# Will this change to a Trainium2 kernel pass its check?

The kernel runs 3 model parts in a row (vitl, musicgen, llama1b) on the 8 cores of one Trainium2 chip. It is written with Tile and Bass and kept as a source tree under src/, which a build step joins into one file. The check builds it, runs it in the instruction-level simulator with the race detector on, and compares the outputs with a reference. The source before the change passes.

## The change

~~~diff
--- a/src/schedule.py
+++ b/src/schedule.py
@@ -127,7 +127,7 @@
     mg_prepare.scale(k, m, "wk", "g_a", range(4))
     consts.fill(k, 3, 3, v.wo[:, 0:512])
     out[0].sums()
-    k.stream.some(4, "load_w2", behind=[first.recv[1]], depth=3)
+    k.stream.some(2, "load_w2", behind=[first.recv[1]], depth=3)
     consts.fill(k, 2, 3, v.wo[:, 0:512])
     out[0].scales()
     consts.fill(k, 2, 3, v.wo[:, 0:512])
@@ -167,7 +167,7 @@
     mg_prepare.scale(k, m, "cq", "g_c")
     merging.some(3, 0)
     own[0].sums()
-    k.stream.some(5, "load_w3", behind=[first.recv[1]], depth=3)
+    k.stream.some(2, "load_w3", behind=[first.recv[1]], depth=3)
     consts.fill(k, 2, 3)
     own[0].scales()
     consts.fill(k, 2, 3)
@@ -196,21 +196,21 @@
     cross[0].open()
     cross[0].sums()
     fold.products(k, "mg_fold_m", mg_prepare.products(m, "mlp"), 3)
-    k.stream.some(4, "load_w4", behind=[first.recv[1]], depth=3)
+    k.stream.some(2, "load_w4", behind=[first.recv[1]], depth=3)
     cross[0].scales()
     fold.biases(k, "mg_fold_m_out", mg_prepare.products(m, "mlp"), 3)
     cross[0].normalize()
     cross[0].leave()
     x.normed(first)
+    mg_prepare.scale(k, m, "up", "g_m", range(5))
     mg_attn.divide(k, m, 1)
     mg_attn.turn(k, m, 1)
     mg_attn.weigh(k, m, 1)
     mg_attn.project(k, m, 1)
     x.scatter_half(second)
-    mg_prepare.scale(k, m, "up", "g_m")
+    mg_prepare.scale(k, m, "up", "g_m", range(5, 8))
     cross[0].low()
     consts.preload(k, F.Gelu_apprx_tanh)
-    merging.some(3, 0)
     mg_mlp.up(k, m, 0)
     k.stream.some(9, "load_c5", behind=[first.hT])
     seen()
@@ -228,9 +228,9 @@
     result.sums()
     llama_rows.leave(k, l)
     x.gather(4, l.odd, l.xT)
+    merging.some(len(merging.units), 0)
     mg_cross.query(k, m, 1)
     mg_cross.peaks(k, m, 1)
-    merging.some(len(merging.units), 0)
     mg_cross.divide(k, m, 1)
     mg_cross.turn(k, m, 1)
     mg_cross.weigh(k, m, 1)
~~~

## Review

The diff reorders calls in src/schedule.py: shorter k.stream.some counts, mg_prepare.scale for "up" split and its first five tiles moved earlier, one merging.some call dropped and another moved up. Around the first two hunks: what calls stand between the changed lines?

~~~text
$ cat -n src/schedule.py | sed -n '100,179p'
100	    own[0].leave()
101	    x.normed(first)
102	    vitl_attn.project(k, v, 1)
103	    x.scatter_half(second)
104	    own[0].low()
105	    mg_prepare.source_flip(k, m)
106	    vitl_mlp.scale(k, v)
107	    consts.preload(k, F.Sigmoid)
108	    fold.products(k, "mg_fold", mg_prepare.products(m, "attn"), 3)
109	    fold.biases(k, "mg_fold_out", mg_prepare.products(m, "attn"), 3)
110	    mg_prepare.source(k, m)
111	    own[1].open()
112	    consts.fill(k, 8, 2, v.wo[:, 0:512])
113	    vitl_mlp.up(k, v, 0)
114	    k.stream.some(7, "load_c2", behind=[first.hT])
115	    own[1].sums()
116	    vitl_mlp.down(k, v, 0, (0,))
117	    mg_prepare.scale(k, m, "wq", "g_a", range(4))
118	    vitl_mlp.down(k, v, 0, (1,))
119	    x.scatter_half(first)
120	    own[1].scales()
121	    own[1].normalize()
122	    own[1].leave()
123	    x.normed(second)
124	    mg_prepare.scale(k, m, "wq", "g_a", range(4, 8))
125	    own[1].low()
126	    out[0].open()
127	    mg_prepare.scale(k, m, "wk", "g_a", range(4))
128	    consts.fill(k, 3, 3, v.wo[:, 0:512])
129	    out[0].sums()
130	    k.stream.some(4, "load_w2", behind=[first.recv[1]], depth=3)
131	    consts.fill(k, 2, 3, v.wo[:, 0:512])
132	    out[0].scales()
133	    consts.fill(k, 2, 3, v.wo[:, 0:512])
134	    out[0].normalize()
135	    out[0].leave()
136	    x.normed(first)
137	    mg_prepare.scale(k, m, "wk", "g_a", range(4, 8))
138	    vitl_mlp.up(k, v, 1)
139	    fold.products(k, "mg_fold_c", mg_prepare.products(m, "cross"), 3)
140	    mg_prepare.scale(k, m, "wv", "g_a")
141	    fold.biases(k, "mg_fold_c_out", mg_prepare.products(m, "cross"), 3)
142	    consts.preload(k, F.Exp)
143	    consts.fill(k, 3, 3, v.wo[:, 0:512])
144	    return out[1]
145	def musicgen(k, v, m, l, merging, out):
146	    x, (first, second) = k.x, k.half
147	    own = [mg_own.attention(k, h, v.y[h]) for h in (0, 1)]
148	    cross = [mg_own.cross(k, h) for h in (0, 1)]
149	    result = mg_own.result(k, 0)
150	    mg_attn.heads(k, m, 0)
151	    k.stream.some(7, "load_c3", behind=[first.hT])
152	    k.pool_after(first.hT)
153	    seen = x.gather_rows(6, v.y[0], first.rows, 24, hold=True)
154	    mg_attn.peaks(k, m, 0)
155	    vitl_mlp.down_pe(k, v, 1, (0,))
156	    mg_attn.divide(k, m, 0)
157	    mg_attn.turn(k, m, 0)
158	    vitl_mlp.down_out(k, v, 1, (0,))
159	    mg_attn.weigh(k, m, 0)
160	    mg_attn.project(k, m, 0)
161	    vitl_mlp.down_pe(k, v, 1, (1,))
162	    x.scatter_half(first)
163	    vitl_mlp.down_out(k, v, 1, (1,))
164	    x.scatter_half(second)
165	    out.open()
166	    own[0].open()
167	    mg_prepare.scale(k, m, "cq", "g_c")
168	    merging.some(3, 0)
169	    own[0].sums()
170	    k.stream.some(5, "load_w3", behind=[first.recv[1]], depth=3)
171	    consts.fill(k, 2, 3)
172	    own[0].scales()
173	    consts.fill(k, 2, 3)
174	    own[0].normalize()
175	    own[0].leave()
176	    x.normed(first)
177	    out.sums()
178	    own[0].low()
179	    merging.some(3, 0)
~~~

The lines show the order around the first two hunks, with merging passed in as a parameter of musicgen; where k.stream and merging are built was not shown. Lines 180 to 259 of src/schedule.py, around the third and fourth hunks: what follows the moved calls?

~~~text
$ cat -n src/schedule.py | sed -n '180,259p'
180	    out.scales()
181	    merging.some(2, 0)
182	    out.normalize()
183	    out.leave()
184	    x.normed(second)
185	    mg_cross.query(k, m, 0)
186	    k.stream.some(7, "load_c4", behind=[first.hT])
187	    mg_cross.peaks(k, m, 0)
188	    merging.some(2, 1)
189	    mg_cross.divide(k, m, 0)
190	    mg_cross.turn(k, m, 0)
191	    mg_cross.weigh(k, m, 0)
192	    mg_cross.project(k, m, 0)
193	    mg_attn.heads(k, m, 1)
194	    x.scatter_half(first)
195	    mg_attn.peaks(k, m, 1)
196	    cross[0].open()
197	    cross[0].sums()
198	    fold.products(k, "mg_fold_m", mg_prepare.products(m, "mlp"), 3)
199	    k.stream.some(4, "load_w4", behind=[first.recv[1]], depth=3)
200	    cross[0].scales()
201	    fold.biases(k, "mg_fold_m_out", mg_prepare.products(m, "mlp"), 3)
202	    cross[0].normalize()
203	    cross[0].leave()
204	    x.normed(first)
205	    mg_attn.divide(k, m, 1)
206	    mg_attn.turn(k, m, 1)
207	    mg_attn.weigh(k, m, 1)
208	    mg_attn.project(k, m, 1)
209	    x.scatter_half(second)
210	    mg_prepare.scale(k, m, "up", "g_m")
211	    cross[0].low()
212	    consts.preload(k, F.Gelu_apprx_tanh)
213	    merging.some(3, 0)
214	    mg_mlp.up(k, m, 0)
215	    k.stream.some(9, "load_c5", behind=[first.hT])
216	    seen()
217	    mg_mlp.down(k, m, 0)
218	    x.scatter_half(first)
219	    own[1].open()
220	    own[1].sums()
221	    own[1].scales()
222	    own[1].normalize()
223	    own[1].leave()
224	    x.normed(second)
225	    own[1].low()
226	    result.open()
227	    consts.preload(k, F.Exp)
228	    result.sums()
229	    llama_rows.leave(k, l)
230	    x.gather(4, l.odd, l.xT)
231	    mg_cross.query(k, m, 1)
232	    mg_cross.peaks(k, m, 1)
233	    merging.some(len(merging.units), 0)
234	    mg_cross.divide(k, m, 1)
235	    mg_cross.turn(k, m, 1)
236	    mg_cross.weigh(k, m, 1)
237	    llama_rows.gain(k, l)
238	    mg_cross.project(k, m, 1)
239	    x.scatter_half(second)
240	def llama1b(k, v, m, l, merging, outs):
241	    x, (first, second) = k.x, k.half
242	    cross, result = mg_own.cross(k, 1), mg_own.result(k, 1)
243	    llama_gate.gate(k, l, 0)
244	    k.stream.some(len(k.stream.parts), "load_last", behind=[l.xT], depth=4)
245	    store_half(k, outs[0], 0, first.rows)
246	    llama_rows.root(k, l)
247	    consts.preload(k, F.Silu)
248	    cross.open()
249	    llama_gate.gate(k, l, 1)
250	    llama_rows.scale(k, l)
251	    llama_gate.gate(k, l, 2)
252	    llama_gate.hidden(k, l, 0)
253	    cross.sums()
254	    llama_gate.gate(k, l, 3)
255	    llama_gate.hidden(k, l, 1)
256	    cross.scales()
257	    llama_gate.hidden(k, l, 2)
258	    llama_gate.hidden(k, l, 3)
259	    cross.normalize()
~~~

Lines 213 and 233 are the merging.some calls the diff moves or drops, and line 244 streams every remaining part with depth 4; the place where merging is built was not in those lines. Where in src/ are merging, the stream class, its some method and the parts list defined?

~~~text
$ grep -rnE 'merging|stream|def some|\.units|\.parts' src
src/vitl/plan.py:3:from src.common.stream import behind_own
src/musicgen/plan.py:2:from src.common.stream import behind_own
src/schedule.py:6:from src.common.stream import LARGE, Stream
src/schedule.py:33:    k.stream = Stream(k)
src/schedule.py:43:    merging = llama_merge.Merging(k, l)
src/schedule.py:45:    out = vitl(k, v, m, l, merging)
src/schedule.py:46:    musicgen(k, v, m, l, merging, out)
src/schedule.py:47:    llama1b(k, v, m, l, merging, outs)
src/schedule.py:56:    k.stream.plan([*mine, *theirs[:9]])
src/schedule.py:58:        k.stream.by_turns(both)
src/schedule.py:59:    k.stream.plan([*theirs[9:], *last[4:]])
src/schedule.py:60:    k.stream.some(3, "load_first")
src/schedule.py:73:    k.stream.some(12, "load_entry", behind=[second.hT])
src/schedule.py:75:def vitl(k, v, m, l, merging):
src/schedule.py:93:    k.stream.some(3, "load_w1", behind=[first.recv[1]], depth=3)
src/schedule.py:114:    k.stream.some(7, "load_c2", behind=[first.hT])
src/schedule.py:130:    k.stream.some(4, "load_w2", behind=[first.recv[1]], depth=3)
src/schedule.py:145:def musicgen(k, v, m, l, merging, out):
src/schedule.py:151:    k.stream.some(7, "load_c3", behind=[first.hT])
src/schedule.py:168:    merging.some(3, 0)
src/schedule.py:170:    k.stream.some(5, "load_w3", behind=[first.recv[1]], depth=3)
src/schedule.py:179:    merging.some(3, 0)
src/schedule.py:181:    merging.some(2, 0)
src/schedule.py:186:    k.stream.some(7, "load_c4", behind=[first.hT])
src/schedule.py:188:    merging.some(2, 1)
src/schedule.py:199:    k.stream.some(4, "load_w4", behind=[first.recv[1]], depth=3)
src/schedule.py:213:    merging.some(3, 0)
src/schedule.py:215:    k.stream.some(9, "load_c5", behind=[first.hT])
src/schedule.py:233:    merging.some(len(merging.units), 0)
src/schedule.py:240:def llama1b(k, v, m, l, merging, outs):
src/schedule.py:244:    k.stream.some(len(k.stream.parts), "load_last", behind=[l.xT], depth=4)
src/common/owner.py:7:        self.k, self.name, self.w, self.parts, self.out, self.norm = k, name, w, parts, out, norm
src/common/owner.py:14:            for i, (lhsT, rows) in enumerate(self.parts):
src/common/owner.py:19:            s.until(s.pe, self.bank, *k.tensors_of(*(x for pair in self.parts for x in pair)), *([self.side, c.unit, c.eps] if self.norm else []))
src/common/stream.py:6:        self.core, self.next, self.parts = core, 0, []
src/common/stream.py:9:        self.parts += [(tensor, *part) for tensor, source in loads for part in in_runs(tensor, source)]
src/common/stream.py:12:        self.parts += [part for turn in zip(*parts) for part in turn]
src/common/stream.py:13:    def some(self, n, name, behind=(), depth=DEPTH):
src/common/stream.py:20:        now, self.parts = self.parts[:n], self.parts[n:]
src/llama1b/rows.py:34:        nc.vector.wait_ge(s.dve.sem, s.dve(nc.vector.tensor_scalar(out=p.parts[:, 0, :], in0=eye, scalar1=r[:, 1:2], scalar2=None, op0=A.mult)))
(48 lines in all)
~~~

The grep placed the stream in src/common/stream.py, where some slices parts in order at line 20, and the plan calls in src/schedule.py at lines 56 to 59. By which queue does each part load, on what does a load wait, and what does it leave behind for a reader?

~~~text
$ cat -n src/common/stream.py | sed -n '1,60p'
1	RING = 12
2	RUN = 1024
3	DEPTH = 8
4	class Stream:
5	    def __init__(self, core):
6	        self.core, self.next, self.parts = core, 0, []
7	        self.ring = [core.tc.alloc_semaphore(f"load{i}") for i in range(RING)]
8	    def plan(self, loads):
9	        self.parts += [(tensor, *part) for tensor, source in loads for part in in_runs(tensor, source)]
10	    def by_turns(self, loads):
11	        parts = [[(tensor, *part) for part in in_runs(tensor, source)] for tensor, source in loads]
12	        self.parts += [part for turn in zip(*parts) for part in turn]
13	    def some(self, n, name, behind=(), depth=DEPTH):
14	        nc, core = self.core.nc, self.core
15	        if behind:
16	            with core.section(f"{name}_behind") as s:
17	                nc.sync.keepalive_nop([nc.sync.lower_ap(t[:]) for t in behind])
18	                s.sp(nc.sync.nop())
19	                s.until(s.sp, *behind)
20	        now, self.parts = self.parts[:n], self.parts[n:]
21	        done, under_way, raised = {}, [], {}
22	        with core.tc.tile_critical(name=name, done=done):
23	            for tensor, dst, src in now:
24	                sem = self.ring[self.next % RING]
25	                self.next += 1
26	                if len(under_way) == depth:
27	                    nc.sync.wait_ge(*under_way.pop(0))
28	                nc.sync.dma_start(out=dst, in_=src).then_inc(sem, 16)
29	                raised[sem] = raised.get(sem, 0) + 16
30	                under_way.append((sem, raised[sem]))
31	                done[(sem, raised[sem])] = [t[:] for t in core.tensors_of(tensor)]
32	def behind_own(w):
33	    return w.rearrange("(q p e) c -> p q (e c)", q=4, e=2)
34	def in_runs(tensor, src):
35	    dst = tensor[:]
36	    if len(dst.shape) == 3 and dst.shape[1] == 2 * src.shape[1]:
37	        dst = dst.rearrange("p (q e) c -> p q (e c)", e=2)
38	    if len(dst.shape) == 2:
39	        return [(dst, src)]
40	    rows, cols = dst.shape[1:]
41	    step = max(1, 1024 // cols)
42	    part = lambda x, j, at: x[:, j : min(j + step, rows), at : min(at + RUN, cols)]
43	    return [(part(dst, j, at), part(src, j, at)) for j in range(0, rows, step) for at in range(0, cols, RUN)]
~~~

src/schedule.py lines 56 to 59 fill the stream plan and merging is built at line 43, as the grep for stream and merging showed. Which tensors are planned in which order, and what does by_turns interleave?

~~~text
$ cat -n src/schedule.py | sed -n '24,99p'
24	from src.vitl.plan import Plan as VitlPlan
25	E = mybir.EngineType
26	def store_half(k, out, h, rows, engines=()):
27	    engines = engines or [k.nc.sync]
28	    for q in range(4):
29	        at = out[192 * h : 192 * h + 192, 256 * q : 256 * q + 256]
30	        engines[q % len(engines)].dma_start(out=at.rearrange("(r i) f -> i r f", i=24), in_=rows[32 * q : 32 * q + 24])
31	def run(tc, ins, outs):
32	    k = Core(tc, ins, outs)
33	    k.stream = Stream(k)
34	    k.half = [Half(k, h) for h in (0, 1)]
35	    v, m, l = VitlPlan(k), MgPlan(k), LlamaPlan(k)
36	    k.first, k.gains = Gains(k, "first", [*v.first, *l.gains]), Gains(k, "gains", [*v.gains, *m.gains])
37	    k.filler = m.wo[:, 0:512]
38	    k.x = Exchange(k, [l.xT, l.all, *(t for w in k.half for t in (*w.recv, w.hT, w.rows, w.rows1))])
39	    with tc.manual_schedule(engines={E.Activation, E.DVE, E.Pool, E.SP}):
40	        stages(k, v, m, l, outs)
41	    k.x.close()
42	def stages(k, v, m, l, outs):
43	    merging = llama_merge.Merging(k, l)
44	    enter(k, v, m, l)
45	    out = vitl(k, v, m, l, merging)
46	    musicgen(k, v, m, l, merging, out)
47	    llama1b(k, v, m, l, merging, outs)
48	def enter(k, v, m, l):
49	    x, (first, second) = k.x, k.half
50	    vitl_enter.load(k, v)
51	    k.first.load(k.nc.scalar)
52	    v.cols.load(k.nc.scalar)
53	    vitl_enter.load_biases(k, v)
54	    consts.build(k)
55	    mine, theirs, last = v.loads(), m.loads(), l.loads()
56	    k.stream.plan([*mine, *theirs[:9]])
57	    for both in (last[0:2], last[2:4]):
58	        k.stream.by_turns(both)
59	    k.stream.plan([*theirs[9:], *last[4:]])
60	    k.stream.some(3, "load_first")
61	    k.gains.load(k.nc.sync)
62	    consts.preload(k, F.Exp)
63	    vitl_enter.scales(k, v)
64	    k.first.spread(7)
65	    for w in k.half:
66	        vitl_enter.leave(k, v, w.h)
67	        x.normed(w)
68	    llama_merge.diagonals(k, l)
69	    consts.rest(k)
70	    v.cols.spread(6)
71	    consts.fill(k, 7, 1, v.wk[:, 0:4, :])
72	    vitl_enter.heads(k, v, 0)
73	    k.stream.some(12, "load_entry", behind=[second.hT])
74	    vitl_enter.heads(k, v, 1)
75	def vitl(k, v, m, l, merging):
76	    x, (first, second) = k.x, k.half
77	    own = [vitl_own.attention(k, v, h) for h in (0, 1)]
78	    out = [vitl_own.result(k, v, h) for h in (0, 1)]
79	    vitl_attn.peaks(k, v, 0)
80	    consts.fill(k, 8, 4, v.wk[:, 0:4, :])
81	    vitl_attn.divide(k, v, 0)
82	    vitl_attn.turn(k, v, 0)
83	    vitl_attn.weigh(k, v, 0)
84	    vitl_attn.project(k, v, 0)
85	    x.scatter_half(first)
86	    vitl_attn.peaks(k, v, 1)
87	    own[0].open()
88	    k.gains.spread(3)
89	    fold.products(k, "vitl_fold", [vitl_mlp.products(v)], 3)
90	    consts.fill(k, 4, 2, v.wo[:, 0:512])
91	    vitl_attn.divide(k, v, 1)
92	    own[0].sums()
93	    k.stream.some(3, "load_w1", behind=[first.recv[1]], depth=3)
94	    vitl_attn.turn(k, v, 1)
95	    own[0].scales()
96	    fold.biases(k, "vitl_fold_out", [vitl_mlp.products(v)], 3)
97	    vitl_mlp.prepare(k, v)
98	    vitl_attn.weigh(k, v, 1)
99	    own[0].normalize()
~~~

The stream hands out parts strictly in order, so the shorter counts make each later some call issue earlier-numbered parts. By lines 60, 73, 93, 114, 130, 151, 170, 186, 199, 215 the old total was 61 parts (3+12+3+7+4+7+5+7+4+9) and the new one is 54. Hazard: a reader emitted before its load. Which MusicGen tensors stand where in the list?

~~~text
$ cat -n src/musicgen/plan.py | sed -n '1,75p'
1	from src.common.ops import BF16, F32
2	from src.common.stream import behind_own
3	class Plan:
4	    def __init__(self, k):
5	        a, ins = k.arena, k.ins
6	        self.ins = {n.removeprefix("musicgen_"): ins[n] for n in ins if n.startswith("musicgen_")}
7	        self.wq, self.wk, self.wv, self.cq = (a.place(f"mg_{n}", f"mg_{n}", [128, 8, 128], BF16) for n in ("wq", "wk", "wv", "cq"))
8	        self.ck, self.cv = (a.place(f"mg_{n}", f"mg_{n}", [128, 6, 128], BF16) for n in ("ck", "cv"))
9	        self.wo, self.co = (a.place(f"mg_{n}", f"mg_{n}", [128, 1024], BF16) for n in ("wo", "co"))
10	        self.up = a.place("mg_up", "mg_up", [128, 8, 512], BF16)
11	        self.down = a.place("mg_down", "mg_down", [128, 4, 1024], BF16)
12	        self.mem = a.place("vitl_entry", "mem", [128, 768], BF16)
13	        self.memT = a.place("vitl_entry", "memT", [128, 6, 128], BF16)
14	        self.kT = a.place("heads", "mem_kT", [128, 128], BF16)
15	        self.v = a.place("heads", "mem_v", [128, 128], BF16)
16	        self.bias = a.place("const", "mg_bias", [128, 3], F32)
17	        self.cbias = a.place("const", "mg_cbias", [128, 1], F32)
18	        self.ubias = a.place("const", "mg_ubias", [128, 4], F32)
19	        self.zero = a.place("const", "mg_zero", [128, 1], F32)
20	        self.gains = [(n, self.ins[n][:]) for n in ("g_a", "b_a", "g_c", "b_c", "g_m", "b_m")]
21	    def loads(self):
22	        i = self.ins
23	        t = lambda n: behind_own(i[n][:, :])
24	        source = lambda n: i[n][:, :].rearrange("(p j) e -> p j e", j=6)
25	        return [(self.mem, i["mem"][:, :]), (self.ck, source("w_ck")), (self.cv, source("w_cv")),
26	                (self.wq, t("w_q")), (self.wk, t("w_k")), (self.wv, t("w_v")), (self.wo, i["w_o"][:, :]), (self.cq, t("w_cq")), (self.co, i["w_co"][:, :]),
27	                (self.up, t("w_up")), (self.down, i["w_down"][:, :].rearrange("(m p) e -> p m e", p=128))]
~~~

Lines 55 to 59 put v.loads, nine of m.loads, then the first four of l.loads, two and two by turns, then the rest. How many parts does the Llama plan contribute, and which tensors are first?

~~~text
$ cat -n src/llama1b/plan.py | sed -n '1,70p'
1	from src.common.ops import BF16, F32
2	from src.common.stream import behind_own
3	from src.llama1b.config import ROWS
4	class Plan:
5	    def __init__(self, k):
6	        a, ins = k.arena, k.ins
7	        self.ins = {n.removeprefix("llama1b_"): ins[n] for n in ins if n.startswith("llama1b_")}
8	        pieces = lambda n, shape: [a.place(f"llama_{n}", f"llama_{n}{i}", shape, BF16, at=8192 * i) for i in range(4)]
9	        self.gate, self.up = pieces("gate", [128, 4, 1024]), pieces("up", [128, 4, 1024])
10	        self.down = pieces("down", [128, 2, 2048])
11	        hid = lambda name, shape, dtype=BF16: a.place("llama_hid", f"l_{name}", shape, dtype)
12	        many = lambda n, name, *spec: [hid(f"{name}{i}", *spec) for i in range(n)]
13	        self.hidT = many(4, "hidT", [128, 2, ROWS])
14	        self.g, self.u, self.act = (many(2, name, [128, 2, ROWS], F32) for name in ("g", "u", "act"))
15	        self.y = hid("y", [128, 512])
16	        self.odd = hid("odd", [128, ROWS])
17	        self.square, self.root = hid("square", [128, 8, ROWS]), hid("root", [ROWS, 2], F32)
18	        self.parts, self.scale = hid("parts", [ROWS, 2, ROWS]), hid("scale", [128, ROWS], F32)
19	        self.xg = many(2, "xg", [128, 4, ROWS])
20	        self.diag = a.place("all", "l_diag", [128, 2, 8, 128], BF16, at=0)
21	        self.xT = a.place("hT", "l_xT", [128, 8, 8, 12], BF16, at=0)
22	        w = k.half[0]
23	        self.send, self.recv = w.send, w.recv
24	        self.all = a.place("all", "l_all", [ROWS, 2048], BF16)
25	        g = self.ins["g_m"]
26	        self.gains = [("g0", g[0:1024]), ("g1", g[1024:2048])]
27	    def wide(self, name):
28	        w = self.ins[name]
29	        for half in (0, 1):
30	            rows = behind_own(w[1024 * half : 1024 * half + 1024, :])
31	            for q in (0, 2):
32	                yield rows[:, q : q + 2, :]
33	    def loads(self):
34	        rows = self.ins["w_down"][:, :].rearrange("(m p) e -> p m e", p=128)
35	        gate, up = (list(zip(t, self.wide(n))) for t, n in ((self.gate, "w_gate"), (self.up, "w_up")))
36	        return [w[i] for t in (0, 1) for w in (gate, up) for i in (t, t + 2)] + [(t, rows[:, 2 * i : 2 * i + 2, :]) for i, t in enumerate(self.down)]
~~~

The order in the list starts with v.loads, per src/schedule.py line 56. How many parts do the tensors in src/vitl/plan.py make under in_runs of src/common/stream.py lines 34 to 43?

~~~text
$ cat -n src/vitl/plan.py | sed -n '1,60p'
1	from src.common.norm import Moments
2	from src.common.ops import BF16, F32
3	from src.common.stream import behind_own
4	from src.common.vectors import Columns
5	class Plan:
6	    def __init__(self, k):
7	        a, ins = k.arena, k.ins
8	        i = self.ins = {n.removeprefix("vitl_"): ins[n] for n in ins if n.startswith("vitl_")}
9	        self.wq, self.wk, self.wv = (a.place(f"vitl_{n}", f"vitl_{n}", [128, 8, 128], BF16) for n in ("wq", "wk", "wv"))
10	        self.wo = a.place("vitl_wo", "vitl_wo", [128, 1024], BF16)
11	        self.up = a.place("vitl_up", "vitl_up", [128, 8, 512], BF16)
12	        self.down = a.place("vitl_down", "vitl_down", [128, 4, 1024], BF16)
13	        entry = lambda name, shape, dtype=BF16: a.place("vitl_entry", name, shape, dtype)
14	        self.y = [a.place("vitl_y", f"vitl_y{h}", [128, 256], BF16) for h in (0, 1)]
15	        self.xown = [entry(f"xown{h}", [96, 256]) for h in (0, 1)]
16	        self.scaled = [entry(f"xscaled{h}", [128, 192], F32) for h in (0, 1)]
17	        self.b_o, self.b_down = (a.place("const", f"vitl_{n}", [4, 256], BF16) for n in ("b_o", "b_down"))
18	        self.gate = [a.place("flipT", f"vitl_gate{m}", [128, 192], F32, at=768 * m) for m in range(4)]
19	        self.moments = Moments(k, "const", "mx", 2)
20	        self.first = [("g_a", i["g_a"][:]), ("b_a", i["b_a"][:])]
21	        self.gains = [("vitl_g_m", i["g_m"][:]), ("vitl_b_m", i["b_m"][:])]
22	        self.cols = Columns(k, "vitl", [(n, i[b][:].unsqueeze(0)) for n, b in (("bq", "b_q"), ("bk", "b_k"), ("bv", "b_v"), ("bup", "b_up"))])
23	        self.bup = a.place("const", "vitl_up_bias", [128, 4], F32)
24	        self.bgate = a.place("const", "vitl_gate_bias", [128, 4], F32)
25	    def loads(self):
26	        i = self.ins
27	        t = lambda n: behind_own(i[n][:, :])
28	        return [(self.wk, t("w_k")), (self.wq, t("w_q")), (self.wv, t("w_v")), (self.wo, i["w_o"][:, :]), (self.up, t("w_up")),
29	                (self.down, i["w_down"][:, :].rearrange("(m p) e -> p m e", p=128))]
~~~

By in_runs the ViT-L plan makes 12 parts, the nine MusicGen tensors 9, gate and up pieces 0 and 2 16, MusicGen up 4 and down 4, and gate and up pieces 1 and 3 16 (numbers 46 to 61). The old total of 61 ends on up piece 3; 54 stops inside up piece 1. Hazards: merging or mg_mlp readers emitted before loads. Where does Merging read gate and up?

~~~text
$ grep -rnE . src/llama1b/merge.py
1:from src.common.ops import F, LEFT, RIGHT
2:def diagonals(k, p):
3:    with k.section("llama_diag") as s:
4:        for a in (0, 1):
5:            for j in range(8):
6:                s.act(k.nc.scalar.activation(out=p.diag[:, a, j, :], in_=k.consts.ident[:], func=F.Copy, scale=k.first[f"g{a}"][:, j : j + 1]))
7:        s.until(s.act, p.diag, k.consts.ident, k.first.wide)
8:def merge(k, p, units, banks):
9:    nc = k.nc
10:    with k.section("llama_merge") as s:
11:        for i, (w, j, side) in enumerate(units):
12:            cols, upper, lower = (LEFT, RIGHT)[side], w[j // 4], w[2 + j // 4]
13:            bank = banks[i % len(banks)]
14:            if i >= len(banks):
15:                nc.tensor.wait_ge(s.act.sem, i + 1 - len(banks))
16:            for a, rows in enumerate((upper, lower)):
17:                ins = nc.tensor.matmul(bank[:], lhsT=p.diag[:, a, j, :], rhs=rows[:, j % 4, cols], start=a == 0, stop=a == 1)
18:            nc.scalar.wait_ge(s.pe.sem, s.pe(ins))
19:            s.act(nc.scalar.activation(out=upper[:, j % 4, cols], in_=bank[:], func=F.Copy))
20:        s.until(s.pe, p.diag, *k.tensors_of(*(w[2 + j // 4] for w, j, _ in units)))
21:        s.until(s.act, *k.tensors_of(*(w[j // 4] for w, j, _ in units)), *banks[: len(units)])
22:class Merging:
23:    def __init__(self, k, p):
24:        self.k, self.p = k, p
25:        self.units = [(w, j, side) for w in (p.gate, p.up) for j in range(4) for side in (0, 1)]
26:    def some(self, n, half):
27:        now, self.units = self.units[:n], self.units[n:]
28:        merge(self.k, self.p, now, self.k.half_banks(half))
~~~

Merging answers: its 16 units read only w[0] and w[2] since j stays below 4, rows that are parts 22 to 37; 34 parts are issued before line 168, where the units of lines 168, 179 and 181 need parts up to 29, and load_c4 ends at 43 before line 188. Open: line 243 calls llama_gate.gate 0 ahead of load_last on line 244. src/llama1b/gate.py is the likely file; which pieces does gate read at m 0?

~~~text
$ cat -n src/llama1b/gate.py | sed -n '1,50p'
1	from src.common.ops import A, F, group
2	from src.llama1b.config import ROWS
3	from src.llama1b.rows import by_core
4	def gate(k, p, g):
5	    bank = k.banks[g]
6	    with k.section(f"llama_gate{g}") as s:
7	        for i, (w, m) in enumerate((w, m) for w in (p.gate, p.up) for m in (2 * g, 2 * g + 1)):
8	            cols = slice(128 * m, 128 * m + 128)
9	            merged = [(w[0][:, j, cols], p.xT[:, :, j, :]) for j in range(4)]
10	            apart = [(w[1 + 2 * a][:, j, cols], by_core(p.xg[a][:, j, :])) for a in (0, 1) for j in range(4)]
11	            group(k, s, by_core(bank[:, ROWS * i : ROWS * i + ROWS]), merged + apart)
12	        s.until(s.pe, p.xT, *p.xg, *(w[i] for w in (p.gate, p.up) for i in (0, 1, 3)), bank)
13	def hidden(k, p, g):
14	    nc, bank, act, dve = k.nc, k.banks[g], k.nc.scalar, k.nc.vector
15	    gate, up, mid = p.g[g % 2], p.u[g % 2], p.act[g % 2]
16	    r = p.scale[:].unsqueeze(1).broadcast_to([128, 2, ROWS])
17	    view = lambda i: bank[:, 2 * ROWS * i : 2 * ROWS * i + 2 * ROWS].rearrange("p (m t) -> p m t", m=2)
18	    with k.section(f"llama_hidden{g}") as s:
19	        act.wait_ge(s.dve.sem, s.dve(dve.tensor_tensor(out=gate[:], in0=view(0), in1=r, op=A.mult)))
20	        n = s.act(act.activation(out=mid[:], in_=gate[:], func=F.Silu))
21	        dve.wait_ge(s.dve.sem, s.dve(dve.tensor_tensor(out=up[:], in0=view(1), in1=r, op=A.mult)))
22	        dve.wait_ge(s.act.sem, n)
23	        s.dve(dve.tensor_tensor(out=p.hidT[g][:], in0=up[:], in1=mid[:], op=A.mult))
24	        s.until(s.dve, p.scale, gate, up, mid, p.hidT[g], bank)
~~~

Lines 9 to 12 of src/llama1b/gate.py show that gate 0 reads up[1] and up[3], rows 0 to 3, while only one part of up[1] (number 54) and none of up[3] is issued by then. Whether that read is refused or waits is open; which bytes it could find depends on placement. Where do llama_up and other arena regions lie, and who places them?

~~~text
$ grep -rnE 'def place|llama_up|llama_gate"|mg_up|class Arena|REGIONS|def tensors_of|def until|def section|allocator|alloc_sbuf|overlap' src
src/musicgen/mlp.py:5:    with k.section(f"mg_up{h}{tiles[0]}") as s:
src/musicgen/plan.py:10:        self.up = a.place("mg_up", "mg_up", [128, 8, 512], BF16)
src/common/owner.py:9:    def section(self, step):
src/common/arena.py:10:    "mg_up": 8 * KB, "mg_down": 8 * KB,
src/common/arena.py:11:    "llama_gate": 32 * KB, "llama_up": 32 * KB, "llama_down": 32 * KB,
src/common/arena.py:39:class Arena:
src/common/arena.py:42:    def place(self, region, name, shape, dtype, at=None):
src/common/arena.py:51:        return self.nc.alloc_sbuf_tensor_at(name, list(shape), dtype, offset=BASE + lo + at)
src/common/core.py:25:    def until(self, count, *tensors):
src/common/core.py:40:    def section(self, name):
src/common/core.py:50:    def tensors_of(self, *views, but=()):
src/build.py:181:    def place(name):
~~~

The grep named src/common/arena.py lines 10, 11, 39, 42 and 51: place ends in alloc_sbuf_tensor_at with an explicit offset, and llama_up has 32 KB. Whether Tile refuses the early read stays undecided, since src/common/core.py was named but not opened. Which regions lie over llama_up, so what bytes would gate 0 meet there?

~~~text
$ cat -n src/common/arena.py | sed -n '1,56p'
1	from src.common.ops import BF16, F32
2	SIZE = {BF16: 2, F32: 4}
3	BASE, END = 16512, 229344
4	KB = 1024
5	WEIGHTS = {
6	    "vitl_wq": 2 * KB, "vitl_wk": 2 * KB, "vitl_wv": 2 * KB, "vitl_wo": 2 * KB,
7	    "vitl_up": 8 * KB, "vitl_down": 8 * KB,
8	    "mg_wq": 2 * KB, "mg_wk": 2 * KB, "mg_wv": 2 * KB, "mg_wo": 2 * KB,
9	    "mg_cq": 2 * KB, "mg_ck": 1536, "mg_cv": 1536, "mg_co": 2 * KB,
10	    "mg_up": 8 * KB, "mg_down": 8 * KB,
11	    "llama_gate": 32 * KB, "llama_up": 32 * KB, "llama_down": 32 * KB,
12	}
13	WORK = {
14	    "all": 2 * 4 * KB,
15	    "hT": 2 * 3 * KB,
16	    "send": 4 * 2 * KB,
17	    "recv": 4 * 2 * KB,
18	    "probs": 4 * 1536,
19	    "flipT": 4 * 1536,
20	    "heads": 3840,
21	    "own": 2 * 2 * KB,
22	    "const": 7 * KB,
23	}
24	def _ends(start, sizes):
25	    out = {}
26	    for name, size in sizes.items():
27	        out[name] = (start, start + size)
28	        start += size
29	    return out, start
30	PLAN, _w = _ends(0, WEIGHTS)
31	_work, _top = _ends(_w, WORK)
32	PLAN |= _work
33	PLAN["vitl_entry"] = PLAN["llama_down"]
34	PLAN["vitl_y"] = PLAN["mg_ck"]
35	PLAN["vitl_rows"] = (PLAN["vitl_wq"][0], PLAN["vitl_wo"][1])
36	PLAN["mg_rows"] = (PLAN["mg_wq"][0], PLAN["mg_wo"][1])
37	PLAN["llama_hid"] = (PLAN["vitl_up"][0], PLAN["vitl_down"][1])
38	assert BASE + _top <= END, BASE + _top - END
39	class Arena:
40	    def __init__(self, nc):
41	        self.nc, self.used = nc, {}
42	    def place(self, region, name, shape, dtype, at=None):
43	        lo, hi = PLAN[region]
44	        size = SIZE[dtype]
45	        for n in shape[1:]:
46	            size *= n
47	        if at is None:
48	            at = self.used.get(region, 0)
49	            self.used[region] = at + (size + 31) // 32 * 32
50	        assert lo + at + size <= hi, (region, name, at, size, hi - lo)
51	        return self.nc.alloc_sbuf_tensor_at(name, list(shape), dtype, offset=BASE + lo + at)
~~~

src/common/arena.py gives llama_up its own 32 KB in WEIGHTS, and the aliases on lines 33 to 37 name other regions, so no other region lies there. Gate 0 would therefore meet unwritten bytes in up[3] and in rows 1 to 3 of up[1]. Left open: whether the build stops such a read before the simulator does. What does the check report?

## Verdict

1. The change shortens load_w2, load_w3 and load_w4 by 2, 3 and 2 parts, moves five of the eight tiles of the "up" scaling earlier and delays three merging units. Stream.some (src/common/stream.py:20) issues parts in list order.
2. The list (src/schedule.py:55-59, the three plans and in_runs) has ViT-L 12, nine MusicGen tensors 9 (to 21), gate and up pieces 0 and 2 16 (to 37), MusicGen up 4 (to 41), down 4 (to 45), gate[1] (to 49), gate[3] (to 53), up[1] (to 57), up[3] (to 61), then Llama down.
3. MusicGen up: load_c4 now ends at 43, before the scaling after line 204. Down: load_w4 ends at 45, before line 217. Both are closed as to issue order.
4. Merging (src/llama1b/merge.py:9-25) reads pieces 0 and 2. Its first eight units need parts up to 29, and 34 are issued by then; later units follow load_c4. Closed. Bank users around line 231 were not opened: open, of low weight.
5. Before, load_c5 ended at 61, exactly up[3]. Now it ends at 54, the first part of up[1]. Gate 0 (src/schedule.py:243) reads all rows of up[1] and up[3] (src/llama1b/gate.py:7-11), ahead of load_last at line 244.
6. llama_up shares no region (src/common/arena.py:11, 33-37), so up[3] and rows 1 to 3 of up[1] are unwritten. This weighs most: likely a bad read. src/common/core.py was not read, so a refusal remains possible.

Forecast: bad read.

## The check

~~~text
tile_stack_vitl_musicgen_llama1b.py: 37 modules, 1470 lines
E   concourse.bass_interp.WorkerFailure: Worker process crashed during simulation: 1 (exit code 1), 2 (exit code 1), 3 (exit code 1), 4 (exit code 1), 5 (exit code 1), 6 (exit code 1), 7 (exit code 1), 8 (exit code 1)
E   Worker 1 raised RuntimeError: Attempt to read data for sbuf tensor timed_kernel/llama_up1_207 (id: 119) accessed memory that's uninitialized [len(self.mem_ids) = 170]
E   caused by RuntimeError: in instruction I-2613: OpDebugInfo(OpDebugInfoData { op_name: None, tensorizer_id: None, filename: Some("tile_stack_vitl_musicgen_llama1b.py"), lineno: Some(24), bass_funcname: Some("common_ops__group"), kernel_name: Some("test_tile_stack_vitl_musicgen_llama1b:timed_kernel"), 
E   (The other workers' errors are in this exception's `raised`, and on stderr.)
1 failed
~~~

## Finding the cause

The check reports an uninitialized read of llama_up1 in a matmul from common_ops group, as weighed; the build did not refuse it. The counts give 54 parts by load_c5 against 61 wanted. Which stream counts now stand in the changed source, in what order?

~~~text
$ grep -rnE 'stream\.some|llama_gate\.gate|merging\.some|seen\(\)|gather\(|scatter_half' src/schedule.py
60:    k.stream.some(3, "load_first")
73:    k.stream.some(12, "load_entry", behind=[second.hT])
85:    x.scatter_half(first)
93:    k.stream.some(3, "load_w1", behind=[first.recv[1]], depth=3)
103:    x.scatter_half(second)
114:    k.stream.some(7, "load_c2", behind=[first.hT])
119:    x.scatter_half(first)
130:    k.stream.some(2, "load_w2", behind=[first.recv[1]], depth=3)
151:    k.stream.some(7, "load_c3", behind=[first.hT])
162:    x.scatter_half(first)
164:    x.scatter_half(second)
168:    merging.some(3, 0)
170:    k.stream.some(2, "load_w3", behind=[first.recv[1]], depth=3)
179:    merging.some(3, 0)
181:    merging.some(2, 0)
186:    k.stream.some(7, "load_c4", behind=[first.hT])
188:    merging.some(2, 1)
194:    x.scatter_half(first)
199:    k.stream.some(2, "load_w4", behind=[first.recv[1]], depth=3)
210:    x.scatter_half(second)
215:    k.stream.some(9, "load_c5", behind=[first.hT])
216:    seen()
218:    x.scatter_half(first)
230:    x.gather(4, l.odd, l.xT)
231:    merging.some(len(merging.units), 0)
239:    x.scatter_half(second)
243:    llama_gate.gate(k, l, 0)
244:    k.stream.some(len(k.stream.parts), "load_last", behind=[l.xT], depth=4)
249:    llama_gate.gate(k, l, 1)
251:    llama_gate.gate(k, l, 2)
254:    llama_gate.gate(k, l, 3)
274:    seen()
275:    x.scatter_half(second)
~~~

The uninitialized read names llama_up1, and src/common/core.py was left unread earlier. What does a section hand to Tile as the completion of its tensors?

~~~text
$ cat -n src/common/core.py | sed -n '1,80p'
1	from concourse import mybir
2	from src.common.arena import Arena
3	from src.common.banks import Banks
4	ENGINES = ("pe", "act", "dve", "pool", "sp")
5	SETS = 4
6	class Count:
7	    def __init__(self, sem):
8	        self.sem, self.n = sem, 0
9	    def __call__(self, ins, by=1):
10	        ins.then_inc(self.sem, by)
11	        self.n += by
12	        return self.n
13	class Section:
14	    def __init__(self, core, name):
15	        self.core, self.name, self.done, self.last = core, name, {}, []
16	        turn = core.turn % SETS
17	        core.turn += 1
18	        self.counts = self.pe, self.act, self.dve, self.pool, self.sp = [Count(s) for s in core.sets[turn]]
19	    def __enter__(self):
20	        self.guard = self.core.tc.tile_critical(name=self.name, done=self.done)
21	        self.guard.__enter__()
22	        return self
23	    def ends(self, count, *tensors):
24	        self.done.setdefault((count.sem, count.n), []).extend(t[:] for t in tensors)
25	    def until(self, count, *tensors):
26	        self.last.append((count, tensors))
27	    def rest(self, *tensors):
28	        self.last += [(count, tensors) for count in self.counts]
29	    def __exit__(self, *exc):
30	        for count, tensors in [*self.last, *((count, ()) for count in self.counts)]:
31	            if count.n:
32	                self.done.setdefault((count.sem, count.n), []).extend(t[:] for t in tensors)
33	        return self.guard.__exit__(*exc)
34	class Core:
35	    def __init__(self, tc, ins, outs):
36	        self.tc, self.nc, self.ins, self.outs = tc, tc.nc, ins, outs
37	        self.arena, self.banks = Arena(tc.nc), Banks(tc.nc)
38	        self.sets = [[tc.alloc_semaphore(f"s{i}_{e}") for e in ENGINES] for i in range(SETS)]
39	        self.turn = 0
40	    def section(self, name):
41	        return Section(self, name)
42	    def half_banks(self, h):
43	        return [self.banks.of(h, 1, i) for i in (0, 1)]
44	    def pool_after(self, tensor):
45	        g = self.nc.gpsimd
46	        with self.section("pool_after") as s:
47	            g.keepalive_nop([g.lower_ap(tensor[:])])
48	            s.pool(g.nop())
49	            s.until(s.pool, tensor)
50	    def tensors_of(self, *views, but=()):
51	        found = {v.tensor.name: v.tensor for v in (x[:] for x in views)}
52	        for t in but:
53	            found.pop(t[:].tensor.name, None)
54	        return list(found.values())
~~~

The crash message names I-2613 in the group function, for llama_up1 only. Does check.log show other tensors read early, such as llama_up3, or any race report, on the eight workers?

~~~text
$ grep -rnE 'uninitialized|Race|conflicting|lineno|Worker' check.log
6:Worker: 1, cores: [0]
7:Worker: 2, cores: [1]
8:Worker: 3, cores: [2]
9:Worker: 4, cores: [3]
10:Worker: 5, cores: [4]
11:Worker: 6, cores: [5]
12:Worker: 7, cores: [6]
13:Worker: 8, cores: [7]
16:Worker 1 failed:
17:RuntimeError: in instruction I-2613: OpDebugInfo(OpDebugInfoData { op_name: None, tensorizer_id: None, filename: Some("tile_stack_vitl_musicgen_llama1b.py"), lineno: Some(24), bass_funcname: Some("common_ops__group"), kernel_name: Some("test_tile_stack_vitl_musicgen_llama1b:timed_k
33:RuntimeError: Attempt to read data for sbuf tensor timed_kernel/llama_up1_207 (id: 119) accessed memory that's uninitialized [len(self.mem_ids) = 170]
34:Worker 3 failed:
35:RuntimeError: in instruction I-2613: OpDebugInfo(OpDebugInfoData { op_name: None, tensorizer_id: None, filename: Some("tile_stack_vitl_musicgen_llama1b.py"), lineno: Some(24), bass_funcname: Some("common_ops__group"), kernel_name: Some("test_tile_stack_vitl_musicgen_llama1b:timed_k
51:RuntimeError: Attempt to read data for sbuf tensor timed_kernel/llama_up1_207 (id: 119) accessed memory that's uninitialized [len(self.mem_ids) = 170]
52:Worker 8 failed:
53:RuntimeError: in instruction I-2613: OpDebugInfo(OpDebugInfoData { op_name: None, tensorizer_id: None, filename: Some("tile_stack_vitl_musicgen_llama1b.py"), lineno: Some(24), bass_funcname: Some("common_ops__group"), kernel_name: Some("test_tile_stack_vitl_musicgen_llama1b:timed_k
69:RuntimeError: Attempt to read data for sbuf tensor timed_kernel/llama_up1_207 (id: 119) accessed memory that's uninitialized [len(self.mem_ids) = 170]
70:Worker 5 failed:
71:RuntimeError: in instruction I-2613: OpDebugInfo(OpDebugInfoData { op_name: None, tensorizer_id: None, filename: Some("tile_stack_vitl_musicgen_llama1b.py"), lineno: Some(24), bass_funcname: Some("common_ops__group"), kernel_name: Some("test_tile_stack_vitl_musicgen_llama1b:timed_k
87:RuntimeError: Attempt to read data for sbuf tensor timed_kernel/llama_up1_207 (id: 119) accessed memory that's uninitialized [len(self.mem_ids) = 170]
88:Worker 7 failed:
89:RuntimeError: in instruction I-2613: OpDebugInfo(OpDebugInfoData { op_name: None, tensorizer_id: None, filename: Some("tile_stack_vitl_musicgen_llama1b.py"), lineno: Some(24), bass_funcname: Some("common_ops__group"), kernel_name: Some("test_tile_stack_vitl_musicgen_llama1b:timed_k
105:RuntimeError: Attempt to read data for sbuf tensor timed_kernel/llama_up1_207 (id: 119) accessed memory that's uninitialized [len(self.mem_ids) = 170]
106:Worker 6 failed:
[cut]
~~~

In the lines shown, workers 1, 3, 5, 7 and 8 stop at the same read of llama_up1. Lengthening load_c5 to 16 parts would reuse the 12 ring semaphores inside one critical block, as load_last also does. How does tile_critical in the library treat a done semaphore that later parts or a later block raise again?

~~~text
$ grep -rnE 'def tile_critical|done=|done:|clear|reuse|rearm' lib/concourse/tile.py
(library or docs, not printed)
~~~

The grep pointed only at clears in lib/concourse/tile.py, for example line 364 on a semaphore that is never cleared, and not at how done is treated. Where do the library or the docs describe a critical block's done semaphores and their clearing?

~~~text
$ grep -rnE 'tile_critical|done.{0,40}(semaphore|value|count)|semaphore.{0,60}(clear|again|reus)' docs
(library or docs, not printed)
~~~

Which lines of the library stub or sources define a critical block and its done mapping?

~~~text
$ grep -rnE 'def .*critical|done: |``done``|done=\{' lib/concourse
(library or docs, not printed)
~~~

The grep in docs pointed to programming-models/02-tile.md lines 140 and 161, on done and the compile stops. Reading there should tell whether 16 parts with two values for one semaphore, and a listed semaphore that a previous block used, are accepted.

~~~text
$ cat -n docs/trainium-docs/programming-models/02-tile.md | sed -n '136,176p'
(library or docs, not printed)
~~~

For sections with done=, the Tile page says that the values are counted from the entry of the section, and that an increment of a listed semaphore is held back until the count of the section before is reached, except for increments from other cores. Does the check pass once load_c5 carries the seven parts taken from load_w2, load_w3 and load_w4?

The message names an uninitialized read of llama_up1 by a matmul from group. Gate 0 (src/llama1b/gate.py lines 7 to 12, called at src/schedule.py line 243) reads all four rows of up[1] and of up[3]. Stream.some gives out parts in list order, and up[1] is numbers 54 to 57, up[3] 58 to 61. The change cut 2, 3 and 2 parts from load_w2, load_w3 and load_w4 without adding them to another block before gate 0, so load_c5 on line 215 ends at 54 instead of 61. The seven missing parts are issued in load_last on line 244, after gate 0 in program order. Sixteen parts in load_c5 restore the total of 61 before gate 0, with the shorter blocks kept.

~~~diff
--- a/src/schedule.py
+++ b/src/schedule.py
@@ -212,7 +212,7 @@
     cross[0].low()
     consts.preload(k, F.Gelu_apprx_tanh)
     mg_mlp.up(k, m, 0)
-    k.stream.some(9, "load_c5", behind=[first.hT])
+    k.stream.some(16, "load_c5", behind=[first.hT])
     seen()
     mg_mlp.down(k, m, 0)
     x.scatter_half(first)
~~~

The uninitialized read of llama_up1 should disappear and the kernel should likely pass. Within load_c5, with depth 8 and 12 ring semaphores, a semaphore raised twice is raised again only after its earlier load was waited for. A smaller doubt remains about the later merging order and its banks.

~~~text
tile_stack_vitl_musicgen_llama1b.py: 37 modules, 1470 lines
Relative error of output 0 in the simulator: 3.860e-03
Relative error of output 1 in the simulator: 5.912e-03
Relative error of output 2 in the simulator: 6.884e-03
1 passed
~~~

## Why

Stream.some in src/common/stream.py hands out parts in list order. The change cut load_w2, load_w3 and load_w4 in src/schedule.py by 2, 3 and 2 parts and lengthened no block before gate 0, so load_c5 ended at part 54 instead of 61. Gate 0 (src/llama1b/gate.py) reads all four rows of up[1], parts 54 to 57, and of up[3], parts 58 to 61, but the missing seven came in load_last, called after it. The check reported an uninitialized read of llama_up1; no printed message names up[3]. Raising load_c5 from 9 to 16, with the rest kept, passed. That run does not separate the shares of up[1] and up[3]. In these runs, gate 0 held where the stream calls before it totalled 61 parts and failed at 54.

Read before the verdict: src/schedule.py:100-179, src/schedule.py:180-259, src/common/stream.py:1-60, src/schedule.py:24-99, src/musicgen/plan.py:1-75, src/llama1b/plan.py:1-70, src/vitl/plan.py:1-60, src/llama1b/gate.py:1-50, src/common/arena.py:1-56.
